# Will this change to a Trainium2 kernel pass its check?

The kernel runs 3 model parts in a row (whispd, granmoe, helium) on the 8 cores of one Trainium2 chip. It is written with Tile and Bass and kept as a source tree under src/, which a build step joins into one file. The check builds it, runs it in the instruction-level simulator with the race detector on, and compares the outputs with a reference. The source before the change passes.

## The change

~~~diff
--- a/src/granmoe/experts.py
+++ b/src/granmoe/experts.py
@@ -36,7 +36,7 @@
         self.dve.wait(k.nc.tensor, f"e{e}")
         for n in range(2):
             for f in range(FT):
-                one = k.nc.tensor.matmul(self.y[n][:], k[f"ehT{e % 2}"][:, f, :], k[f"wd{e}"][:, f, n * 512:(n + 1) * 512],
+                one = k.nc.tensor.matmul(self.y[n][:], k[f"ehT{e % 2}"][:, f, :], k[f"wd{e}{'ab'[n]}"][:, f, :],
                                          start=e == 0 and f == 0, stop=e == LAST and f == FT - 1)
             if e == LAST or n:
                 self.pe.mark(one, f"d{e}b" if e == LAST and n else f"d{e}")
@@ -95,7 +95,7 @@
             out.setdefault(steps.key(step), []).extend(t[:] for t in tiles)
         for e in range(EXPERTS):
             add(self.pe, f"gu{e}", k[f"wg{e}"], k[f"wu{e}"])
-            add(self.pe, f"d{e}b" if e == LAST else f"d{e}", k[f"wd{e}"])
+            add(self.pe, f"d{e}b" if e == LAST else f"d{e}", k[f"wd{e}a"], k[f"wd{e}b"])
         add(self.pe, "norm", k["sqT"])
         add(self.pe, f"gu{LAST}", k["xgT"])
         add(self.pe, f"t{LAST}", k["hid0"], k["hid1"])
--- a/src/granmoe/loads.py
+++ b/src/granmoe/loads.py
@@ -6,7 +6,11 @@
             yield Gate(part[1:-1])
             continue
         src = k.ins[f"granmoe_w_{names[part[0]]}"][int(part[1]), :, :].rearrange("(k p) f -> p k f", p=128)
-        yield from pieces(Load("w" + part, src), 2 if part[0] == "d" else 4)
+        if part[0] == "d":
+            for n in range(2):
+                yield from pieces(Load("w" + part + "ab"[n], src[:, :, n * 512:(n + 1) * 512]), 2)
+        else:
+            yield from pieces(Load("w" + part, src), 4)
 def gates(k):
     yield Load("gates", k.ins["granmoe_gates"][:, :])
 
--- a/src/granmoe/plan.py
+++ b/src/granmoe/plan.py
@@ -5,7 +5,7 @@
 BUFS = [
     *[Buf(f"wg{e}", (128, DT, F), BF16, FROM[e], "g_exp") for e in range(4)],
     *[Buf(f"wu{e}", (128, DT, F), BF16, FROM[e], "g_exp") for e in range(4)],
-    *[Buf(f"wd{e}", (128, FT, D), BF16, FROM[e], "g_exp") for e in range(4)],
+    *[Buf(f"wd{e}{n}", (128, FT, D // 2), BF16, FROM[e], "g_exp") for e in range(4) for n in "ab"],
     Buf("gates", (T, 4), BF16, "w_in", "g_exp"),
     Buf("xT", (128, UNIQUE, T), BF16, "g_in", "h_in"),
     Buf("xgT", (128, DT, T), BF16, "g_in", "g_exp"),
--- a/src/schedule.py
+++ b/src/schedule.py
@@ -25,7 +25,7 @@
     yield Gate("mix1")
     yield from wloads.second(k)
     yield from hloads.past(k, "k")
-    yield from gloads.loads(k, "[mix2] g0 u0 d0 g1 [low] u1 d1 g2 u2 d2 g3 u3 d3")
+    yield from gloads.loads(k, "[mix2] g0 u0 g1 u1 [low] d0 g2 u2 d1 g3 u3 d2 d3")
     yield from hloads.weights(k, "kv")
     yield Gate("parts")
     yield from hloads.weights(k, "q")
~~~

## Review

The diff splits each wd tile into halves a and b and reorders the expert loads: u1 moves ahead of Gate low, d0 moves behind it, and d1 and d2 come later. This look starts at the matmul hunk of src/granmoe/experts.py: what do the gu, transpose and down steps wait on, and which semaphore counts do they mark?

~~~text
$ cat -n src/granmoe/experts.py | sed -n '1,80p'
1	from src.common.consts import eps
2	from src.common.dt import ACT, ALU, BF16, F32
3	from src.common.steps import Steps
4	from src.granmoe.config import D, DT, EPS, EXPERTS, F, FT, T, UNIQUE
5	LAST = EXPERTS - 1
6	PE_STEPS = "norm gu0 t0 gu1 d0 t1 gu2 d1 t2 gu3 d2 t3 d3 d3b"
7	ACT_STEPS = "log rstd s0 s1 s2 s3 y1"
8	DVE_STEPS = "weight h0 e0 h1 e1 h2 e2 h3 e3 y0"
9	class Experts:
10	    def __init__(self, k):
11	        self.k, tile = k, k.banks.tile
12	        self.pe, self.act, self.dve = Steps(k, "experts_pe", PE_STEPS), Steps(k, "experts_act", ACT_STEPS), Steps(k, "experts_dve", DVE_STEPS)
13	        self.gate = [tile(2 * i, (T, F), F32, "gate_ps") for i in range(2)]
14	        self.up = [tile(2 * i + 1, (T, F), F32, "up_ps") for i in range(2)]
15	        self.turned = [tile(4 + i, (128, FT, T), BF16, "hidT_ps") for i in range(2)]
16	        self.y = [tile(6 + n, (T, 512), F32, "y_ps") for n in range(2)]
17	    def products(self, e, tiles):
18	        k, i = self.k, e % 2
19	        for c in tiles:
20	            for ps, w in ((self.gate[i], k[f"wg{e}"]), (self.up[i], k[f"wu{e}"])):
21	                one = k.nc.tensor.matmul(ps[:], k["xgT"][:, c, :], w[:, c, :], start=c == 0, stop=c == DT - 1)
22	        return one
23	    def token_squares(self):
24	        k = self.k
25	        for c in range(DT):
26	            one = k.nc.tensor.matmul(self.y[1][:, 0:1], k["sqT"][:, c % UNIQUE, :], k["ones"][:, 0:1], start=c == 0, stop=c == DT - 1)
27	        self.pe.mark(one, "norm")
28	    def turn(self, e):
29	        k, i = self.k, e % 2
30	        self.dve.wait(k.nc.tensor, f"h{e}")
31	        for f in range(FT):
32	            one = k.nc.tensor.transpose(self.turned[i][:, f, :], k[f"hid{i}"][:, f * 128:(f + 1) * 128], k["ident"][:])
33	        self.pe.mark(one, f"t{e}")
34	    def down(self, e):
35	        k = self.k
36	        self.dve.wait(k.nc.tensor, f"e{e}")
37	        for n in range(2):
38	            for f in range(FT):
39	                one = k.nc.tensor.matmul(self.y[n][:], k[f"ehT{e % 2}"][:, f, :], k[f"wd{e}"][:, f, n * 512:(n + 1) * 512],
40	                                         start=e == 0 and f == 0, stop=e == LAST and f == FT - 1)
41	            if e == LAST or n:
42	                self.pe.mark(one, f"d{e}b" if e == LAST and n else f"d{e}")
43	    def tensor(self):
44	        first, second = range(DT // 2), range(DT // 2, DT)
45	        self.products(0, first)
46	        self.token_squares()
47	        self.pe.mark(self.products(0, second), "gu0")
48	        for e in range(EXPERTS):
49	            if e < LAST:
50	                if e:
51	                    self.dve.wait(self.k.nc.tensor, f"h{e - 1}")
52	                self.products(e + 1, first)
53	                self.turn(e)
54	                self.pe.mark(self.products(e + 1, second), f"gu{e + 1}")
55	            else:
56	                self.turn(e)
57	            self.down(e)
58	    def scalar(self):
59	        k, a, rstd = self.k, self.k.nc.scalar, self.k["rstd_g"]
60	        self.pe.wait(a, "norm")
61	        self.act.mark(a.activation(rstd[:], self.y[1][:, 0:1], ACT.Ln, bias=eps(k, EPS, T), scale=1.0 / D), "log")
62	        self.act.wait(a, "log")
63	        self.act.mark(a.activation(rstd[:], rstd[:], ACT.Exp, scale=-0.5), "rstd")
64	        k.nc.scalar.preload_act_table(ACT.Silu)
65	        self.act.wait(a, "rstd")
66	        for e in range(EXPERTS):
67	            i = e % 2
68	            self.pe.wait(a, f"gu{e}")
69	            if e > 1:
70	                self.dve.wait(a, f"h{e - 2}")
71	            self.act.mark(a.activation(k[f"sg{i}"][:], self.gate[i][:], ACT.Silu, scale=rstd[:]), f"s{e}")
72	        self.pe.wait(a, f"d{LAST}b")
73	        self.act.mark(a.copy(k["yb"][:, 512:], self.y[1][:]), "y1")
74	    def vector(self):
75	        k, v = self.k, self.k.nc.vector
76	        self.act.wait(v, "rstd")
77	        self.dve.mark(v.tensor_scalar(k["weight"][:], k["gates"][:], k["rstd_g"][:], None, ALU.mult), "weight")
78	        self.dve.wait(v, "weight")
79	        for e in range(EXPERTS):
80	            i = e % 2
~~~

Lines 6 and 43-57 give the tensor order gu0, t0, gu1, d0, t1, gu2, d1, t2, gu3, d2, t3, d3, d3b, and down() marks d0 to d2 once, after n=1. No wait for a weight load stands in these lines. This look reads on to the release hunk: which steps end which tiles?

~~~text
$ cat -n src/granmoe/experts.py | sed -n '80,125p'
80	            i = e % 2
81	            self.act.wait(v, f"s{e}")
82	            if e > 1:
83	                self.pe.wait(v, f"t{e - 2}")
84	            one = v.scalar_tensor_tensor(k[f"hid{i}"][:], self.up[i][:], k["weight"][:, e:e + 1], k[f"sg{i}"][:], ALU.mult, ALU.mult)
85	            self.dve.mark(one, f"h{e}")
86	            self.pe.wait(v, f"t{e}")
87	            if e > 1:
88	                self.pe.wait(v, f"d{e - 2}")
89	            self.dve.mark(v.tensor_copy(k[f"ehT{i}"][:], self.turned[i][:]), f"e{e}")
90	        self.pe.wait(v, f"d{LAST}")
91	        self.dve.mark(v.tensor_copy(k["yb"][:, :512], self.y[0][:]), "y0")
92	    def finished(self):
93	        k, out = self.k, {}
94	        def add(steps, step, *tiles):
95	            out.setdefault(steps.key(step), []).extend(t[:] for t in tiles)
96	        for e in range(EXPERTS):
97	            add(self.pe, f"gu{e}", k[f"wg{e}"], k[f"wu{e}"])
98	            add(self.pe, f"d{e}b" if e == LAST else f"d{e}", k[f"wd{e}"])
99	        add(self.pe, "norm", k["sqT"])
100	        add(self.pe, f"gu{LAST}", k["xgT"])
101	        add(self.pe, f"t{LAST}", k["hid0"], k["hid1"])
102	        add(self.pe, f"d{LAST}b", k["ehT0"], k["ehT1"], k["ident"], k["ones"])
103	        add(self.act, "log", k["eps"])
104	        add(self.act, f"s{LAST}", *self.gate, k["rstd_g"])
105	        add(self.act, "y1", self.y[1], k["yb"])
106	        add(self.dve, "weight", k["gates"])
107	        add(self.dve, f"h{LAST}", *self.up, k["sg0"], k["sg1"], k["weight"])
108	        add(self.dve, f"e{LAST}", *self.turned)
109	        add(self.dve, "y0", self.y[0], k["yb"])
110	        return out
111	def run(k):
112	    x = Experts(k)
113	    with k.tc.tile_critical(name="experts", done=x.finished()):
114	        x.tensor()
115	        x.scalar()
116	        x.vector()
117	    for steps in (x.pe, x.act, x.dve):
118	        steps.all_marked()
~~~

This look opens the plan hunk in src/granmoe/plan.py: from which point does each wd, wg and wu tile take its memory, until which point does it hold it, and what does FROM contain?

~~~text
$ cat -n src/granmoe/plan.py | sed -n '1,50p'
1	from src.common.arena import Buf
2	from src.common.dt import BF16, F32
3	from src.granmoe.config import D, DT, F, FT, ROWS, T, UNIQUE
4	FROM = ("w_in", "w_mix1", "w_cross", "w_out2")
5	BUFS = [
6	    *[Buf(f"wg{e}", (128, DT, F), BF16, FROM[e], "g_exp") for e in range(4)],
7	    *[Buf(f"wu{e}", (128, DT, F), BF16, FROM[e], "g_exp") for e in range(4)],
8	    *[Buf(f"wd{e}", (128, FT, D), BF16, FROM[e], "g_exp") for e in range(4)],
9	    Buf("gates", (T, 4), BF16, "w_in", "g_exp"),
10	    Buf("xT", (128, UNIQUE, T), BF16, "g_in", "h_in"),
11	    Buf("xgT", (128, DT, T), BF16, "g_in", "g_exp"),
12	    Buf("sqT", (128, UNIQUE, T), BF16, "g_in", "g_exp"),
13	    Buf("rstd_g", (T, 1), F32, "g_exp", "g_exp"),
14	    Buf("weight", (T, 4), F32, "g_exp", "g_exp"),
15	    *[Buf(f"{n}{i}", (T, F), BF16, "g_exp", "g_exp") for n in ("sg", "hid") for i in range(2)],
16	    *[Buf(f"ehT{i}", (128, FT, T), BF16, "g_exp", "g_exp") for i in range(2)],
17	    Buf("yb", (T, D), BF16, "g_exp", "h_attn"),
18	    Buf("rx5", (96, 2, D), BF16, "w_sum", "h_in"),
19	    Buf("rx6", (128, D), BF16, "g_in", "h_mix"),
20	    Buf("sel16", (T, ROWS), BF16, "w_in", "g_mix"),
21	    Buf("sum16", (128, ROWS), BF16, "w_in", "h_mix"),
22	    Buf("x16", (ROWS, 768), BF16, "g_mix", "h_mix"),
23	    Buf("y16", (ROWS, D), BF16, "g_mix", "end"),
24	    Buf("rx7", (T, D), BF16, "g_exp", "end"),
25	]
~~~

FROM in src/granmoe/plan.py line 4 opens the expert weights at w_in, w_mix1, w_cross and w_out2, all held to g_exp, and finished() releases each down tile at its d step. This look opens the schedule hunk: where do w_in, w_mix1, w_cross, w_out2, mix2 and low stand against the loads?

~~~text
$ cat -n src/schedule.py | sed -n '1,75p'
1	from concourse.mybir import EngineType
2	from src.common import consts, ids, norms, stream, vectors, warm
3	from src.common.background import Background
4	from src.common.dt import ACT
5	from src.common.exchange import opened
6	from src.common.stream import Gate
7	from src.granmoe import config as gconfig, enter as genter, experts, loads as gloads, plan as gplan, result as gresult, select
8	from src.helium import attn, config as hconfig, enter as henter, loads as hloads, out as hout, past, plan as hplan, qkv as hqkv, rope
9	from src.whispd import config as wconfig, cross_attn, enter, ffn, loads as wloads, masks, memory, mix, plan, qkv, result, self_attn
10	from src.whispd.out_proj import Out
11	STAGES = ["w_in", "w_qkv", "w_self", "w_mix1", "w_out1", "w_cq", "w_cross", "w_mix2", "w_out2", "w_up", "w_down", "w_sum",
12	          "g_in", "g_exp", "g_mix", "h_in", "h_qkv", "h_attn", "h_mix", "h_out", "end"]
13	GROUPS = [*wconfig.VECTORS, *hconfig.VECTORS]
14	SHARDS = {**wconfig.SHARDS, **gconfig.SHARDS, **hconfig.SHARDS}
15	def bufs():
16	    small = [*consts.bufs("w_in", "end"), *ids.bufs("w_in", "end"), *vectors.bufs(GROUPS, "w_in", "h_in")]
17	    return [*small, *plan.BUFS, *gplan.BUFS, *hplan.BUFS]
18	def loads(k):
19	    yield from wloads.loads(k)
20	    yield from hloads.trig(k)
21	    yield from wloads.small(k)
22	    for group in hconfig.VECTORS:
23	        yield from vectors.loads(k, group)
24	    yield from gloads.gates(k)
25	    yield Gate("mix1")
26	    yield from wloads.second(k)
27	    yield from hloads.past(k, "k")
28	    yield from gloads.loads(k, "[mix2] g0 u0 d0 g1 [low] u1 d1 g2 u2 d2 g3 u3 d3")
29	    yield from hloads.weights(k, "kv")
30	    yield Gate("parts")
31	    yield from hloads.weights(k, "q")
32	    yield from hloads.past(k, "v")
33	    yield from hloads.weights(k, "o")
34	def setup(k):
35	    k.vec = vectors.Vectors(k, GROUPS)
36	    k.stream = stream.Stream(k, loads(k))
37	    consts.zeros(k)
38	    k.ids = ids.Ids(k.nc)
39	    k.stage("w_in")
40	    k.nc.scalar.preload_act_table_set(norms.TABLES)
41	    consts.make(k)
42	def self_setup(k):
43	    g = k.nc.gpsimd
44	    masks.run(k)
45	    qkv.set_ones(k, k["v1"])
46	    g.memset(k["pT1"][:, :, 96:], 0.0)
47	def late_setup(k):
48	    g = k.nc.gpsimd
49	    qkv.set_ones(k, k["cv0"])
50	    consts.diagonal(k, "minus_ident", -1.0)
51	    ids.load(k)
52	def self_attention(k, bg):
53	    with opened(k, k["rx1"][:], stream="half", among_all=False) as x:
54	        k.stage("w_qkv")
55	        qkv.run(k, lambda: k.vec.widen(wconfig.VECTORS[1], 4))
56	        late_setup(k)
57	        k.stage("w_self")
58	        self_attn.run(k, bg)
59	        memory.value_bias(k, 2)
60	        k.stage("w_mix1")
61	        x.to_half("mix1", k["mix1"], lambda: k.nc.gpsimd.memset(k["pT2"][:, :, 96:], 0.0))
62	def cross_attention(k, bg, pair, keys, values):
63	    bg.step(7)
64	    pair.to_pair("keys", *keys, memory.KEY_ENGINES, 0)
65	    ffn.constants(k)
66	    def summed():
67	        bg.step(2)
68	    def fill():
69	        bg.step(2)
70	        k.vec.widen(wconfig.VECTORS[2], 2)
71	        bg.step()
72	    k.stage("w_out1")
73	    out = Out(k, "bo_row")
74	    out.run("rx1", "woA", "woB", enter.own_rows(k), "x_1", "h2", "h2T", "whispd_g_c", "whispd_b_c", summed, fill)
75	    bg.step()
~~~

The schedule hunk uses Gate, the loads hunk uses Load and pieces, and the plan hunk uses Buf. This look asks over src/ where these are defined and consumed, and where the gate names mix2 and low occur.

~~~text
$ grep -rnE 'class (Gate|Load|Buf|Arena)|def pieces|Gate\(|Gate\)|"low"|"mix2"|\bwd\b|wd\{|"w" ?\+|arena|BUFS|w_cross|w_out2' src
src/main.py:6:    with tc.sbuf_pool(name="arena", bufs=1) as sbuf, tc.sbuf_pool(name="small", bufs=1) as small, tc.psum_pool(name="banks", bufs=1) as psum:
src/schedule.py:11:STAGES = ["w_in", "w_qkv", "w_self", "w_mix1", "w_out1", "w_cq", "w_cross", "w_mix2", "w_out2", "w_up", "w_down", "w_sum",
src/schedule.py:17:    return [*small, *plan.BUFS, *gplan.BUFS, *hplan.BUFS]
src/schedule.py:25:    yield Gate("mix1")
src/schedule.py:30:    yield Gate("parts")
src/schedule.py:81:        k.stage("w_cross")
src/schedule.py:84:        mix.turn(k, k["mix2"], k["mixn2"], (4, 5))
src/schedule.py:88:        x.to_half("mix2", k["mix2"], lambda: select.rows(k))
src/schedule.py:94:        k.stage("w_out2")
src/schedule.py:109:        x.gather("low", k["part"][:].rearrange("p c t -> p (c t)"), "R p n -> S p R n")
src/common/ids.py:3:from src.common.arena import Buf
src/common/ctx.py:1:from src.common.arena import Arena
src/common/ctx.py:6:        self.arena = Arena(sbuf, bufs, stages)
src/common/ctx.py:10:        return self.arena[name]
src/common/ctx.py:12:        self.arena.now = self.arena.at[name]
src/common/arena.py:5:class Buf(NamedTuple):
src/common/arena.py:30:class Arena:
src/common/stream.py:4:class Load(NamedTuple):
src/common/stream.py:9:class Gate(NamedTuple):
src/common/stream.py:11:def pieces(one, count):
src/common/stream.py:26:            if isinstance(one, Gate):
src/common/stream.py:32:            if not k.arena.open(one.buf):
src/common/consts.py:1:from src.common.arena import Buf
src/common/vectors.py:2:from src.common.arena import Buf
src/whispd/plan.py:1:from src.common.arena import Buf
src/whispd/plan.py:4:BUFS = [
src/whispd/plan.py:10:    Buf("bcv_all", (HALF, COLS), F32, "w_self", "w_cross"),
src/whispd/plan.py:26:    Buf("x_1", (HALF, D), F32, "w_out1", "w_out2"),
src/whispd/plan.py:29:    *[Buf(n, (128, KT, COLS), BF16, "w_in", {"wcq": "w_cq", "wck": "w_out1", "wcv": "w_cross"}[n]) for n in ("wcq", "wck", "wcv")],
src/whispd/plan.py:32:    Buf("memT", (128, KT, S // 2), BF16, "w_in", "w_cross"),
src/whispd/plan.py:33:    *[Buf(f"{n}{i}", (rows, S // 2), BF16, "w_in", "w_cross") for n, rows in (("ckA", 128), ("ckB", 64)) for i in range(2)],
src/whispd/plan.py:34:    *[Buf(f"cv{i}", (128, 6, HEADS, E + 1), BF16, "w_in", "w_cross") for i in range(2)],
src/whispd/plan.py:35:    Buf("cq01", (128, 2, HALF), BF16, "w_cq", "w_cross"),
src/whispd/plan.py:36:    Buf("cq2", (64, HALF), BF16, "w_cq", "w_cross"),
src/whispd/plan.py:37:    Buf("diag2", (HALF, 3, HALF), BF16, "w_cross", "w_cross"),
src/whispd/plan.py:38:    Buf("pT2", (128, 36, 128), BF16, "w_mix1", "w_cross"),
src/whispd/plan.py:39:    Buf("mixn2", (HALF, COLS), BF16, "w_cross", "w_cross"),
src/whispd/plan.py:40:    Buf("mix2", (128, 2, HALF), BF16, "w_in", "w_out2"),
src/whispd/plan.py:41:    Buf("rx2", (128, GROUPS + GROUPS // 2, HALF), BF16, "w_in", "w_out2"),
src/whispd/plan.py:42:    Buf("wcoA", (128, 4, D), BF16, "w_in", "w_out2"),
(60 lines in all)
~~~

The grep places Load, Gate and pieces in src/common/stream.py, with an arena.open test at line 32; in src/schedule.py the low gather stands at line 109. This look follows them: how does the stream stop at a closed tile or Gate, and on which queues do loads go?

~~~text
$ cat -n src/common/stream.py | sed -n '1,70p'
1	from typing import NamedTuple
2	from src.common import order
3	RING = 16
4	class Load(NamedTuple):
5	    buf: str
6	    src: object
7	    part: object = slice(None)
8	    queue: str = "sync"
9	class Gate(NamedTuple):
10	    mark: str
11	def pieces(one, count):
12	    n = one.src.shape[1] // count
13	    assert n * count == one.src.shape[1], one.buf
14	    for i in range(count):
15	        cut = (slice(None), slice(i * n, (i + 1) * n))
16	        yield one._replace(src=one.src[cut], part=cut)
17	class Stream:
18	    def __init__(self, k, loads):
19	        self.k, self.loads, self.next, self.count = k, list(loads), 0, 0
20	        self.held = None
21	        self.sems = [k.tc.alloc_semaphore(f"load{i}") for i in range(RING)]
22	    def advance(self):
23	        k = self.k
24	        while self.next < len(self.loads):
25	            one = self.loads[self.next]
26	            if isinstance(one, Gate):
27	                if one.mark not in k.marks:
28	                    return
29	                self.held = k.marks[one.mark]
30	                self.next += 1
31	                continue
32	            if not k.arena.open(one.buf):
33	                return
34	            first = self.next
35	            while self.next < len(self.loads) and getattr(self.loads[self.next], "buf", None) == one.buf:
36	                self.next += 1
37	            self.issue(self.loads[first:self.next])
38	    def issue(self, parts):
39	        k, sem = self.k, self.sems[self.count % RING]
40	        self.count += 1
41	        tile = k[parts[0].buf]
42	        with k.tc.tile_critical(name=f"load_{parts[0].buf}", done={(sem, 16 * len(parts)): [tile[:]]}) as section:
43	            for one in parts:
44	                getattr(k.nc, one.queue).dma_start(out=tile[one.part], in_=one.src).then_inc(sem, 16)
45	        if self.held is not None:
46	            order.after(k, section, self.held, "loads wait for the exchange")
47	            self.held = None
~~~

The same grep places Buf and Arena in src/common/arena.py. This look asks how the byte offsets of a tile are chosen, whether a changed tile size moves other tiles, and what the arena checks when a tile is used outside its stages.

~~~text
$ cat -n src/common/arena.py | sed -n '1,75p'
1	from typing import NamedTuple
2	from src.common.dt import nbytes
3	LIMIT = 200 * 1024
4	STEP = 64
5	class Buf(NamedTuple):
6	    name: str
7	    shape: tuple
8	    dtype: object
9	    first: str
10	    last: str
11	def lay_out(bufs, stages):
12	    at = {s: i for i, s in enumerate(stages)}
13	    span = {b.name: (at[b.first], at[b.last], -(-nbytes(b.shape, b.dtype) // STEP) * STEP) for b in bufs}
14	    assert len(span) == len(bufs), "two buffers of one name"
15	    placed, offsets = [], {}
16	    for b in sorted(bufs, key=lambda b: (span[b.name][0] - span[b.name][1], -span[b.name][2])):
17	        first, last, size = span[b.name]
18	        assert first <= last, b
19	        busy = sorted((o, o + n) for o, n, f, l in placed if f <= last and first <= l)
20	        o = 0
21	        for lo, hi in busy:
22	            if o + size <= lo:
23	                break
24	            o = max(o, hi)
25	        placed.append((o, size, first, last))
26	        offsets[b.name] = o
27	    top = max(o + n for o, n, _, _ in placed)
28	    assert top <= LIMIT, f"SBUF plan takes {top} of {LIMIT} bytes"
29	    return offsets, top
30	class Arena:
31	    def __init__(self, pool, bufs, stages):
32	        self.pool, self.bufs, self.tiles = pool, {b.name: b for b in bufs}, {}
33	        self.at = {s: i for i, s in enumerate(stages)}
34	        self.now = 0
35	        self.offsets, self.top = lay_out(bufs, stages)
36	    def open(self, name):
37	        return self.at[self.bufs[name].first] <= self.now
38	    def __getitem__(self, name):
39	        b = self.bufs[name]
40	        assert self.at[b.first] <= self.now <= self.at[b.last], f"{name} is used outside its stages ({b.first} to {b.last})"
41	        if name not in self.tiles:
42	            self.tiles[name] = self.pool.tile(list(b.shape), b.dtype, name=name, offset=self.offsets[name])
43	        return self.tiles[name]
~~~

Lines 25-33 of src/schedule.py put the expert loads after Gate mix1 and before Gate parts. This look reads the rest of the stage order there: where are the gathers of mix2 and low, and where do the experts run relative to the gates?

~~~text
$ cat -n src/schedule.py | sed -n '75,154p'
75	    bg.step()
76	    k.stage("w_cq")
77	    cross_attn.queries(k)
78	    bg.drain()
79	    pair.to_pair("values", *values, memory.VALUE_ENGINES, 1)
80	    with opened(k, k["rx2"][:], stream="half", among_all=False) as x:
81	        k.stage("w_cross")
82	        rope.prepare(k)
83	        cross_attn.run(k)
84	        mix.turn(k, k["mix2"], k["mixn2"], (4, 5))
85	        pair.pair_sent(keys[0], memory.KEY_ENGINES, 0)
86	        pair.pair_sent(values[0], memory.VALUE_ENGINES, 1)
87	        k.stage("w_mix2")
88	        x.to_half("mix2", k["mix2"], lambda: select.rows(k))
89	    k.vec.widen(hconfig.VECTORS[0], 4)
90	    rope.finish(k, 7)
91	    warm.run(k, 18, 3)
92	def feed_forward(k):
93	    with opened(k, k["rx3"][:]) as x:
94	        k.stage("w_out2")
95	        out = Out(k, "bco_row")
96	        gelu = lambda: k.nc.scalar.preload_act_table(ACT.Gelu_apprx_tanh)
97	        down = []
98	        def fill():
99	            warm.run(k, 3, 5)
100	            down.append(ffn.Down(k, (6, 7)))
101	            warm.run(k, 4, 5)
102	        out.run("rx2", "wcoA", "wcoB", k["x_1"], "x_2", "h3", "h3T", "whispd_g_m", "whispd_b_m", lambda: None, fill, gelu, "x_2b")
103	        k.stage("w_up")
104	        ffn.up(k)
105	        k.nc.scalar.preload_act_table_set(norms.TABLES)
106	        k.stage("w_down")
107	        down[0].run()
108	        k.stage("w_sum")
109	        x.gather("low", k["part"][:].rearrange("p c t -> p (c t)"), "R p n -> S p R n")
110	    select.sums(k, "sum16")
111	    select.sums(k, "sum12")
112	    with opened(k, k["rx3b"][:], stream="side") as x:
113	        x.gather("high", k["partb"][:].rearrange("p c t -> p (c t)"), "R p n -> S p R n")
114	    past.run(k)
115	    warm.run(k, 25, 2)
116	def whispd(k):
117	    bg = Background(memory.units(k))
118	    keys, values = ([part(k, j) for j in range(2)] for part in (memory.key_parts, memory.value_parts))
119	    with opened(k, *keys[1], *values[1], stream="pair", sends=2) as pair:
120	        self_setup(k)
121	        warm.run(k, 18, 7)
122	        found = enter.stats(k)
123	        k.stream.advance()
124	        enter.run(k, *found)
125	        warm.run(k, 2, 7)
126	        pair.meet()
127	    self_attention(k, bg)
128	    cross_attention(k, bg, pair, keys, values)
129	    feed_forward(k)
130	def granmoe(k):
131	    k.stage("g_in")
132	    with opened(k, k["rx6"][:], stream="side") as parts:
133	        parts.meet()
134	    with opened(k, k["rx5"][:]) as x:
135	        genter.run(k, (6, 7))
136	        k.stage("g_exp")
137	        experts.run(k)
138	        k.stage("g_mix")
139	        x.start("tokens", k["yb"][hconfig.ROWS, :], repeat="R (h t) d -> S (R t) h d", sizes=dict(h=2))
140	        parts.start("parts", k["yb"][:], rearrange="R (S t) d -> S (R t) d")
141	        x.finish()
142	    parts.finish()
143	    k.nc.scalar.preload_act_table_set(norms.TABLES)
144	    result.high(k, 1)
145	    result.rows(k, 2)
146	    genter.own_rows(k, 3)
147	def helium(k):
148	    k.stage("h_in")
149	    henter.run(k)
150	    henter.token_norms(k)
151	    k.stage("h_qkv")
152	    hqkv.run(k)
153	    with opened(k, k["rx8"][:]) as heads:
154	        k.stage("h_attn")
~~~

src/common/stream.py lines 38-44 put each load in a critical section whose done entry names one of 16 ring semaphores, so four more tiles shift which loads share one; src/common/arena.py lines 11-28 re-place every tile. This look asks in docs what done promises for a semaphore used by two sections.

~~~text
$ grep -rnE 'done=|done (count|semaphore|entr)|same semaphore|`done`' docs
(library or docs, not printed)
~~~

The grep pointed to 02-tile.md lines 118-160: done values count from the entry of the section and several sections may share one semaphore. This look reads lines 133-166 of that page: what keeps a later load on the same ring semaphore from meeting the wait of an earlier one?

~~~text
$ cat -n docs/trainium-docs/programming-models/02-tile.md | sed -n '133,166p'
(library or docs, not printed)
~~~

Line 157 of 02-tile.md says that an increment of a listed semaphore is held back until the count of the section before it is complete, so the shifted ring is ordered. Open remains the 200 KiB limit in src/common/arena.py line 28. This look asks which tiles of src/whispd/plan.py compete with the halves.

~~~text
$ cat -n src/whispd/plan.py | sed -n '1,75p'
1	from src.common.arena import Buf
2	from src.common.dt import BF16, F32
3	from src.whispd.config import COLS, D, E, GROUPS, HALF, HEADS, KT, LOW, S
4	BUFS = [
5	    Buf("x2", (HALF, 2, D), BF16, "w_in", "w_out1"),
6	    Buf("h1", (HALF, 2, D), BF16, "w_in", "w_qkv"),
7	    Buf("h1T", (128, KT, 2 * HALF), BF16, "w_in", "w_self"),
8	    *[Buf(n, (128, KT, COLS), BF16, "w_in", {"wv": "w_self"}.get(n, "w_qkv")) for n in ("wq", "wk", "wv")],
9	    Buf("bv_row", (1, COLS), BF16, "w_in", "w_self"),
10	    Buf("bcv_all", (HALF, COLS), F32, "w_self", "w_cross"),
11	    Buf("q01", (128, 2, HALF), BF16, "w_qkv", "w_self"),
12	    Buf("q2", (64, HALF), BF16, "w_qkv", "w_self"),
13	    Buf("kA", (128, 2 * HALF), BF16, "w_qkv", "w_self"),
14	    Buf("kB", (64, 2 * HALF), BF16, "w_qkv", "w_self"),
15	    Buf("v1", (HALF, 2, HEADS, E + 1), BF16, "w_in", "w_self"),
16	    *[Buf(n, (HALF, 2, HALF), BF16, "w_in", "w_self") for n in ("mask", "maskT")],
17	    Buf("diag1", (HALF, 3, HALF), BF16, "w_self", "w_self"),
18	    Buf("pT1", (HALF, 6, 128), BF16, "w_in", "w_self"),
19	    Buf("mixn1", (HALF, COLS), BF16, "w_self", "w_self"),
20	    Buf("mix1", (128, 2, HALF), BF16, "w_in", "w_out1"),
21	    Buf("rx1", (128, GROUPS + GROUPS // 2, HALF), BF16, "w_in", "w_out1"),
22	    Buf("woA", (128, 4, D), BF16, "w_in", "w_out1"),
23	    Buf("woB", (128, 2, D), BF16, "w_in", "w_out1"),
24	    *[Buf(n, (1, D), BF16, "w_in", "w_down") for n in ("bo_row", "bco_row")],
25	    Buf("quarter_eye", (HALF + 1, HALF), BF16, "w_in", "w_down"),
26	    Buf("x_1", (HALF, D), F32, "w_out1", "w_out2"),
27	    Buf("h2", (HALF, D), BF16, "w_out1", "w_out1"),
28	    Buf("h2T", (128, KT, HALF), BF16, "w_out1", "w_cq"),
29	    *[Buf(n, (128, KT, COLS), BF16, "w_in", {"wcq": "w_cq", "wck": "w_out1", "wcv": "w_cross"}[n]) for n in ("wcq", "wck", "wcv")],
30	    Buf("bcv_row", (1, COLS), BF16, "w_in", "w_self"),
31	    *[Buf(f"mem{i}", (128, 3, D), BF16, "w_in", "w_mix1") for i in range(2)],
32	    Buf("memT", (128, KT, S // 2), BF16, "w_in", "w_cross"),
33	    *[Buf(f"{n}{i}", (rows, S // 2), BF16, "w_in", "w_cross") for n, rows in (("ckA", 128), ("ckB", 64)) for i in range(2)],
34	    *[Buf(f"cv{i}", (128, 6, HEADS, E + 1), BF16, "w_in", "w_cross") for i in range(2)],
35	    Buf("cq01", (128, 2, HALF), BF16, "w_cq", "w_cross"),
36	    Buf("cq2", (64, HALF), BF16, "w_cq", "w_cross"),
37	    Buf("diag2", (HALF, 3, HALF), BF16, "w_cross", "w_cross"),
38	    Buf("pT2", (128, 36, 128), BF16, "w_mix1", "w_cross"),
39	    Buf("mixn2", (HALF, COLS), BF16, "w_cross", "w_cross"),
40	    Buf("mix2", (128, 2, HALF), BF16, "w_in", "w_out2"),
41	    Buf("rx2", (128, GROUPS + GROUPS // 2, HALF), BF16, "w_in", "w_out2"),
42	    Buf("wcoA", (128, 4, D), BF16, "w_in", "w_out2"),
43	    Buf("wcoB", (128, 2, D), BF16, "w_in", "w_out2"),
44	    Buf("x_2", (HALF, D), F32, "w_out2", "w_down"),
45	    Buf("x_2b", (HALF + 1, D), BF16, "w_in", "w_down"),
46	    Buf("h3", (HALF, D), BF16, "w_out2", "w_out2"),
47	    Buf("h3T", (128, KT, HALF), BF16, "w_out2", "w_up"),
48	    Buf("wup", (128, KT, D), BF16, "w_in", "w_up"),
49	    Buf("wdown", (128, KT, D), BF16, "w_in", "w_down"),
50	    Buf("hidT", (128, KT, HALF), BF16, "w_up", "w_down"),
51	    Buf("part", (128, KT, LOW), BF16, "w_mix2", "g_in"),
52	    Buf("partb", (128, KT, HALF - LOW), BF16, "w_mix2", "g_mix"),
53	    Buf("y0Tb", (128, KT, 64), BF16, "g_mix", "g_mix"),
54	    Buf("y0", (128, D), BF16, "g_mix", "end"),
55	    Buf("y0b", (64, D), BF16, "g_mix", "end"),
56	    Buf("rx3", (128, 8, KT * LOW), BF16, "w_mix2", "g_in"),
57	    Buf("rx3b", (128, 8, KT * (HALF - LOW)), BF16, "w_mix2", "g_mix"),
58	]
~~~

src/common/arena.py line 16 sorts by span and then size, so late tiles also bear on the top. This look asks which Buf entries of src/helium and which dimension constants under it stand beside the expert tiles.

~~~text
$ grep -rnE 'Buf\(|^[A-Z][A-Z_, ]* = [^"]*$' src/helium
src/helium/config.py:3:B, D, E, PAST = 24, 2048, 128, 128
src/helium/config.py:4:G = 2
src/helium/config.py:5:N = B * G
src/helium/config.py:6:DT = D // 128
src/helium/config.py:7:UNIQUE = 8
src/helium/config.py:8:OUT = D // 8
src/helium/config.py:9:EPS = 1e-06
src/helium/config.py:10:SCALE = 0.088388348
src/helium/config.py:11:ROWS = slice(1, 48, 2)
src/helium/plan.py:4:BUFS = [
src/helium/plan.py:5:    Buf("hwq", (128, DT, G * E), BF16, "g_in", "h_qkv"),
src/helium/plan.py:6:    Buf("hwk", (128, DT, E), BF16, "g_in", "h_qkv"),
src/helium/plan.py:7:    Buf("hwv", (128, DT, E), BF16, "g_in", "h_qkv"),
src/helium/plan.py:8:    Buf("hwo", (128, DT, OUT), BF16, "g_in", "h_out"),
src/helium/plan.py:9:    Buf("kpast", (PAST, B, E), BF16, "w_mix1", "w_sum"),
src/helium/plan.py:10:    Buf("vpast", (PAST, B, E), BF16, "g_in", "h_attn"),
src/helium/plan.py:11:    Buf("kT", (E, B, PAST), BF16, "w_sum", "h_attn"),
src/helium/plan.py:12:    Buf("trig", (2, 64), BF16, "w_in", "g_exp"),
src/helium/plan.py:13:    Buf("trig2", (2, 128), BF16, "w_cross", "w_mix2"),
src/helium/plan.py:14:    Buf("trig_col", (128, 2), F32, "w_cross", "w_mix2"),
src/helium/plan.py:15:    Buf("swap", (128, 128), F32, "w_cross", "w_mix2"),
src/helium/plan.py:16:    Buf("turn", (128, 128), BF16, "w_mix2", "h_qkv"),
src/helium/plan.py:17:    Buf("ones_f", (128, 128), F32, "w_cross", "h_attn"),
src/helium/plan.py:18:    Buf("hx", (128, UNIQUE, B), BF16, "h_in", "h_out"),
src/helium/plan.py:19:    Buf("hxg", (128, DT, N), BF16, "h_in", "h_qkv"),
src/helium/plan.py:20:    Buf("hsq", (128, UNIQUE, B), BF16, "h_in", "h_in"),
src/helium/plan.py:21:    Buf("sum12", (8 * B // 2, B // 2), BF16, "w_in", "h_in"),
src/helium/plan.py:22:    Buf("hrstd", (128, N), F32, "h_in", "h_qkv"),
src/helium/plan.py:23:    Buf("hvT", (E, N), BF16, "h_qkv", "h_attn"),
src/helium/plan.py:24:    Buf("hq_f", (E, N), BF16, "h_qkv", "h_qkv"),
src/helium/plan.py:25:    Buf("hk_f", (E, N), BF16, "h_qkv", "h_qkv"),
src/helium/plan.py:26:    Buf("hq", (E, N), BF16, "h_qkv", "h_attn"),
src/helium/plan.py:27:    Buf("hk", (E, N), BF16, "h_qkv", "h_attn"),
src/helium/plan.py:28:    Buf("hv", (N, E), BF16, "h_qkv", "h_attn"),
src/helium/plan.py:29:    Buf("hs", (PAST, N), BF16, "h_attn", "h_attn"),
src/helium/plan.py:30:    Buf("hprod", (E, N), F32, "h_attn", "h_attn"),
src/helium/plan.py:31:    Buf("hdiag", (N, N), BF16, "h_attn", "h_attn"),
src/helium/plan.py:32:    Buf("hnew", (N, N), BF16, "h_attn", "h_attn"),
src/helium/plan.py:33:    Buf("hp", (PAST, N), BF16, "h_attn", "h_attn"),
src/helium/plan.py:34:    Buf("hinv", (E, N), F32, "h_attn", "h_attn"),
(45 lines in all)
~~~

The plans show late competitors of the halves, such as hwo and vpast (g_in) and rx3b (w_mix2), against wd2 from w_cross and wd3 from w_out2. The values of LOW and of F in granmoe were not printed, so the exact top against the 200 KiB limit stays open.

## Verdict

1. The change splits each wd tile into column halves, each with its own load, and moves u1 before the low gate and d0 behind it. 2. Values: down() uses half n for y[n], the same columns as before; start, stop and marks are unchanged (experts.py 37-42). 3. Lost wait or release: Tile orders an instruction in the body of a done section behind the work scheduled ahead of that section on the tensors that the instruction uses (02-tile.md 153); finished() releases both halves at d0 to d2 or d3b, after the n=1 matmuls. 4. Semaphores: more loads shift the 16-entry ring (stream.py 39). The increments of these loads, made by the core itself, are held back until the section before has its count (02-tile.md 157), so no semaphore race is seen. 5. Order: u1 opens at w_mix1 (plan.py 4 and 7), before mix2. All expert tiles open by w_out2, before low at schedule.py 109, and experts.run stands at 137. No cycle is seen. 6. PSUM: banks 0-7 in experts.py 13-16 are untouched; e0 follows rstd through weight, so d0 does not overwrite the squares early. 7. Memory weighs most: arena.py 16 sorts by span, then size. wd0 and wd1 likely keep their bytes. hwo or vpast may now be placed before the halves of wd2 or wd3; hwo and vpast start at g_in and likely fit in bytes freed by earlier tiles. Total bytes are equal, but the top was not computed, so this stays open and is weighed as unlikely to fail.

Forecast: passes.

## The check

~~~text
tile_stack_whispd_granmoe_helium.py: 48 modules, 1556 lines
Relative error of output 0 in the simulator: 4.920e-03
Relative error of output 1 in the simulator: 5.107e-03
Relative error of output 2 in the simulator: 6.102e-03
1 passed
~~~

## What the pass rests on

The result shows that the changed kernel passes. The safety of the halves rests on the done value 16 * len(parts) in src/common/stream.py line 42, since each half arrives by two transfers. This look asks where the library handles SemaphoreRace, RaceCondition and the counts listed in done.

~~~text
$ grep -rnE 'SemaphoreRace|RaceCondition|does not add|largest listed|beyond the (largest|last)|more than the (largest|last)' lib/concourse
(library or docs, not printed)
~~~

This look asks what docs say about a wait below the full count of several transfers on one semaphore, and how the race detector judges it.

~~~text
$ grep -rnE 'race detector|SemaphoreRace|RaceCondition|partial|lower value|smaller value|values? in `done=`|largest' docs/trainium-docs/programming-models
(library or docs, not printed)
~~~

The first look pointed to lib/concourse/race_detector.pyi lines 41-53 and 141, and 02-tile.md lines 161 and 168 require the largest listed value to equal what the body adds. This look asks how the detector decides that a semaphore value proves a transfer complete.

~~~text
$ cat -n lib/concourse/race_detector.pyi | sed -n '90,160p'
(library or docs, not printed)
~~~

The stub lines did not show how a wait below the full count is judged. The attempt keeps the full count listed, as 02-tile.md lines 161 and 168 ask, and lists each wd half at 16. Does the detector report the early read, and under which name?

Each half such as wd0a arrives by two transfers of 16 increments each on one ring semaphore (src/granmoe/loads.py with pieces(..., 2), src/common/stream.py lines 42-44). The done value 16 * len(parts) = 16 * 2 = 32 makes the down matmuls of src/granmoe/experts.py wait for both. With the tile listed at 16, either transfer, or a mixture of both, can meet the wait, and a matmul may read the rows f of a half that has not arrived. The kernel should then fail with a data race or a semaphore race reported by the detector.

~~~diff
--- a/src/common/stream.py
+++ b/src/common/stream.py
@@ -39,7 +39,8 @@
         k, sem = self.k, self.sems[self.count % RING]
         self.count += 1
         tile = k[parts[0].buf]
-        with k.tc.tile_critical(name=f"load_{parts[0].buf}", done={(sem, 16 * len(parts)): [tile[:]]}) as section:
+        early = parts[0].buf[:2] == "wd" and parts[0].buf[-1] in "ab"
+        with k.tc.tile_critical(name=f"load_{parts[0].buf}", done={(sem, 16 * len(parts)): [], (sem, 16 if early else 16 * len(parts)): [tile[:]]}) as section:
             for one in parts:
                 getattr(k.nc, one.queue).dma_start(out=tile[one.part], in_=one.src).then_inc(sem, 16)
         if self.held is not None:
~~~

The build should succeed. The simulator's race detector should then stop the run with a RaceCondition, likely its kind SemaphoreRace, at a tensor-engine wait on a load semaphore, or at a matmul that reads a wd half.

~~~text
tile_stack_whispd_granmoe_helium.py: 48 modules, 1557 lines
E   concourse.bass_interp.WorkerRaceCondition: Worker process crashed during simulation: 1 (exit code 1), 2 (exit code 1), 3 (exit code 1), 4 (exit code 1), 5 (exit code 1), 6 (exit code 1), 7 (exit code 1), 8 (exit code 1)
E   Worker 1 raised bass_rust.SemaphoreRace: PE (I-2743) waits for semaphore $116 load15 >= 32, which can be met by SP (I-2556) (incremented it to 32) and also by SP (I-2557) (incremented it to 48): on hardware the wait may pass after either.
E   (The other workers' errors are in this exception's `raised`, and on stderr.)
1 failed
~~~

## Why

Each wd half is loaded by two transfers that each add 16 to one ring semaphore, and src/common/stream.py line 42 lists the tile at 16 * len(parts), here 32 above the count at entry. That version passed. With the halves listed at 16, worker 1 raised SemaphoreRace: a PE wait for load15 >= 32 could be met by SP I-2556, which brought it to 32, or by I-2557, which brought it to 48. The message names no tile; if these are the two pieces of one half, the entry count was 16 and the wait covered one piece. The runs do not isolate the new load order, the shifted ring or the arena placement. In these runs, listing wd tiles loaded in two pieces at the count of both held, and listing the halves at the count of one failed.

Read before the verdict: src/granmoe/experts.py:1-80, src/granmoe/experts.py:80-125, src/granmoe/plan.py:1-50, src/schedule.py:1-75, src/common/stream.py:1-70, src/common/arena.py:1-75, src/schedule.py:75-154, docs/trainium-docs/programming-models/02-tile.md:133-166, src/whispd/plan.py:1-75.
